# Will this change to a Trainium2 kernel pass its check?

The kernel runs 3 model parts in a row (sdxl, openelm, qwen317) on the 8 cores of one Trainium2 chip. It is written with Tile and Bass and kept as a source tree under src/, which a build step joins into one file. The check builds it, runs it in the instruction-level simulator with the race detector on, and compares the outputs with a reference. The source before the change passes.

## The change

~~~diff
--- a/src/common/order.py
+++ b/src/common/order.py
@@ -16,7 +16,7 @@
         self.take(10**6)
 def warm(k, count, cols=512, ps=None):
     ps = k.bank("warm", [P, 512]) if ps is None else ps
-    for _ in range(count * 4 // 3):
+    for _ in range(count):
         k.nc.tensor.matmul(ps[:, 0:cols], k.ident[:], k.zeros[:, 0:cols], start=True, stop=True)
 def after(tc, later, earlier, reason):
     info = mybir.DependencyInfo(mybir.DependencyClass.Sync, mybir.DependencyReason.DATA)
--- a/src/qwen317/ffn.py
+++ b/src/qwen317/ffn.py
@@ -9,13 +9,13 @@
     hT, hid, part = k.tile("q_hT_all"), k.tile("q_hid"), k.tile("q_part")
     rhs = lambda n: hT[:, :, 16 * n : 16 * n + 16]
     acts = [k.tile(f"q_act{n}") for n in range(6)]
-    meanwhile()
     reads = [hT, *(k.tile(f"q_w{n}{j}") for n in ("gate", "up") for j in range(6))]
     pipeline.hidden(k, "mm", reads, hid, P, cfg.KT, rhs, lambda i, n, cols: weight(k, i, n, cols), cfg.MTS, ACT.Silu, acts)
     down = lambda c, mt: k.tile(f"q_wdown{c}")[:, mt, :]
     pipeline.down(k, "mm", [hid, *(k.tile(f"q_wdown{c}") for c in range(4))], part, [part[:, c, :] for c in range(4)], lambda mt: hid[:, mt, :], down, len(cfg.MTS), 512)
     src = part[:].rearrange("p c n -> p (c n)").rearrange("p (j n) -> p j n", n=cfg.PIECE)
-    k.exchange.scatter("q_part_all", src, "R (S q) j c -> S (j q) R c")
+    k.exchange.scatter("q_part_all", src, "R (S q) j c -> S (j q) R c", hold="sent")
+    meanwhile()
 def finish(k):
     nc, got, y = k.nc, k.tile("q_part_all"), k.tile("q_y")
     ps = k.bank("wide", [P, cfg.PIECE])
--- a/src/schedule.py
+++ b/src/schedule.py
@@ -121,7 +121,7 @@
     q_inputs.residual(k)
     ffn.reduce(k, 0, ffn.begin(k, 0, "wide"))
     k.filler.drain()
-    k.exchange.open(["q_part_all", *LAST], held=0)
+    k.exchange.open(["q_part_all", *LAST], held=1)
 def qwen(k):
     resume(k, "q_ffn")
     k.arena.set_banks(tr=(0, 1), mm=(2, 3, 6, 7), bg=(4, 5), wide=(0, 1), warm=(4,))
~~~

## Review

The diff passes hold="sent" to k.exchange.scatter, moves meanwhile() behind it in src/qwen317/ffn.py, and raises held from 0 to 1 in src/schedule.py. Where are scatter, open, held and hold defined and used over the whole of src/?

~~~text
$ grep -rnE 'held|hold\b|hold=|exchange\.(open|scatter|close)|def (scatter|open|close)|meanwhile' src
src/sdxl/selfattn.py:71:    k.exchange.scatter("s_op_all", src, "R (S q) a c -> S (a q) R c", hold="sent")
src/sdxl/ckv.py:18:    k.exchange.gather("s_ckv_all", own[:].rearrange("p t c -> p (t c)"), "R p c -> S p R c", dst=k.tile("s_ckv_all")[:].rearrange("p r t c -> p r (t c)"), hold="sent")
src/sdxl/ffn.py:24:        k.exchange.gather(f"s_h3T_all{par}", own[:].rearrange("p k n -> p (k n)"), "R p c -> S p R c", hold="arrived" if par == 1 else None)
src/sdxl/ffn.py:44:    k.exchange.scatter(f"s_part_all{par}", part[:].rearrange("p j h c -> p (j h) c"), "R (S q) a c -> S (a q) R c", hold="arrived" if par == 1 else None)
src/qwen317/inputs.py:18:    rms_split(k, h[:], y[:], cfg.EPS, cfg.WIDTH, parts, "q_rms", meanwhile=lambda: k.filler.take(1))
src/qwen317/inputs.py:26:    k.exchange.gather("q_hT_all", hT[:].rearrange("p n q -> p (n q)"), "R p c -> S p R c", hold="arrived")
src/qwen317/ffn.py:8:def run(k, meanwhile):
src/qwen317/ffn.py:12:    meanwhile()
src/qwen317/ffn.py:18:    k.exchange.scatter("q_part_all", src, "R (S q) j c -> S (j q) R c")
src/schedule.py:41:    k.exchange.open(["s_kv_peer", "s_op_all", "s_ckv_all"], held=3)
src/schedule.py:69:    k.exchange.open(["s_h3T_all1", "s_h3T_all0", "s_part_all1"], held=2)
src/schedule.py:90:def openelm(k):
src/schedule.py:91:    k.exchange.open(["o_kvT_all", "o_h2T_all"], held=2)
src/schedule.py:109:    k.exchange.open(["o_part_all0", "o_part_all1", "q_hT_all", "s_part_all0", "s_y_all1"], held=2)
src/schedule.py:124:    k.exchange.open(["q_part_all", *LAST], held=0)
src/schedule.py:149:        k.exchange.close()
src/common/exchange.py:11:    def open(self, names, held):
src/common/exchange.py:14:        self.block = self.k.tc.collective(replica_groups=GROUPS, shared_outs=[t[:] for t in tiles], sems=len(names) + held)
src/common/exchange.py:17:    def close(self):
src/common/exchange.py:21:    def _broadcast(self, name, src, dst, hold=None, **form):
src/common/exchange.py:22:        dst, local = self.k.tile(name)[:] if dst is None else dst, self.local.pop() if hold else None
src/common/exchange.py:24:        self._wait(name, inc, local, self.k.nc.gpsimd.remote_dma_broadcast_local_sem_inc, src, dst, hold)
src/common/exchange.py:25:    def _wait(self, name, inc, local, local_inc, src, dst, hold):
src/common/exchange.py:26:        if hold:
src/common/exchange.py:28:        self.cc.wait_inc(self.sems[name], inc, acquire=[dst], block_collective=hold == "arrived")
src/common/exchange.py:29:    def gather(self, name, src, pattern, dst=None, hold=None):
src/common/exchange.py:30:        return self._broadcast(name, src, dst, hold, repeat=pattern)
src/common/exchange.py:31:    def scatter(self, name, src, pattern, dst=None, hold=None):
src/common/exchange.py:32:        return self._broadcast(name, src, dst, hold, rearrange=pattern)
src/common/norms.py:9:def layer_norm_pair(k, outs, xs, eps, tag, early=None, meanwhile=None):
src/common/norms.py:23:    if meanwhile:
src/common/norms.py:24:        meanwhile()
src/common/norms.py:25:def rms_split(k, out, x, eps, width, parts, tag, gain=None, meanwhile=None):
src/common/norms.py:38:    if meanwhile:
src/common/norms.py:39:        meanwhile()
src/openelm/inputs.py:21:    rms_split(k, h[:], ps[:], cfg.EPS, cfg.WIDTH, [(k.sums[32], slice(0, cfg.PIECE))], "o_rms1", k.tile("o_row_g_a")[:], meanwhile=lambda: k.filler.take(1))
src/openelm/attn.py:50:    rms_split(k, h2[:], out[:], cfg.EPS, cfg.WIDTH, [(k.sums[32], slice(0, cfg.PIECE))], "o_rms2", k.tile("o_row_g_m")[:], meanwhile=lambda: k.filler.take(1))
src/openelm/attn.py:52:    k.exchange.gather("o_h2T_all", hT[:].rearrange("p m c -> p (m c)"), "R p c -> S p R c", hold="arrived")
src/openelm/ffn.py:26:    k.exchange.scatter(f"o_part_all{half}", part[:], "R (S q) j c -> S (j q) R c", dst=k.tile(f"o_part_all{half}")[0:64, :, :], hold="arrived" if half == 0 else None)
src/openelm/qkv.py:33:    k.exchange.gather("o_kvT_all", kvT[:, 0:96], "R p c -> S p R c", hold="arrived")
~~~

The grep listed open, _broadcast and _wait in src/common/exchange.py and showed that hold is handled at lines 22 to 28, with held added to the semaphore count at line 14. What does hold="sent" do to the local semaphore and to the wait, and how are semaphores handed out?

~~~text
$ cat -n src/common/exchange.py | sed -n '1,60p'
1	from concourse import mybir
2	from concourse.replica_groups import get_cc_xor_peer_info
3	from src.common.core import CORES
4	GROUPS = [list(range(CORES))]
5	class Exchange:
6	    def __init__(self, k):
7	        self.k, self.block, self.cc, self.sems = k, None, None, {}
8	    def zero(self, names):
9	        for n in names:
10	            self.k.nc.gpsimd.memset(self.k.tile(n)[:], 0.0)
11	    def open(self, names, held):
12	        self.close()
13	        tiles = [self.k.tile(n) for n in names]
14	        self.block = self.k.tc.collective(replica_groups=GROUPS, shared_outs=[t[:] for t in tiles], sems=len(names) + held)
15	        self.cc = self.block.__enter__()
16	        self.sems, self.local = dict(zip(names, self.cc.sems)), list(self.cc.sems[len(names) :])
17	    def close(self):
18	        if self.block is not None:
19	            self.block.__exit__(None, None, None)
20	            self.block = None
21	    def _broadcast(self, name, src, dst, hold=None, **form):
22	        dst, local = self.k.tile(name)[:] if dst is None else dst, self.local.pop() if hold else None
23	        inc = self.cc.remote_dma_broadcast_einops(dst, src, remote_sem=self.sems[name], local_sem=local, **form)
24	        self._wait(name, inc, local, self.k.nc.gpsimd.remote_dma_broadcast_local_sem_inc, src, dst, hold)
25	    def _wait(self, name, inc, local, local_inc, src, dst, hold):
26	        if hold:
27	            self.sent = self.cc.wait_inc(local, local_inc, acquire_for_writing=[src], block_collective=True)
28	        self.cc.wait_inc(self.sems[name], inc, acquire=[dst], block_collective=hold == "arrived")
29	    def gather(self, name, src, pattern, dst=None, hold=None):
30	        return self._broadcast(name, src, dst, hold, repeat=pattern)
31	    def scatter(self, name, src, pattern, dst=None, hold=None):
32	        return self._broadcast(name, src, dst, hold, rearrange=pattern)
33	    def swap(self, name, src):
34	        dst, sem, local = self.k.tile(name)[:], self.sems[name], self.local.pop()
35	        for arm in self.k.tc.SwitchCoreId([mybir.EngineType.Pool], n=128):
36	            peer = get_cc_xor_peer_info(arm.logical, 1)
37	            engines = bin(peer.peer_dma_mask).count("1")
38	            self.cc.remote_dma(dst, src, remote_sem=sem, local_sem=local, pid=peer.peer_pid, routing_id=peer.peer_routing_id, dma_engine_mask=peer.peer_dma_mask)
39	        self._wait(name, engines, local, engines, src, dst, "arrived")
40	    def to_first(self, name, src):
41	        dst, sem = self.k.tile(name), self.sems[name]
42	        for arm in self.k.tc.SwitchCoreId([mybir.EngineType.Pool], n=128):
43	            rank = arm.logical % CORES
44	            if rank:
45	                peer = get_cc_xor_peer_info(arm.logical, rank)
46	                self.cc.remote_dma(dst[:, rank, :], src, remote_sem=sem, pid=peer.peer_pid, routing_id=peer.peer_routing_id, dma_engine_mask=peer.peer_dma_mask)
47	            else:
48	                peers = [get_cc_xor_peer_info(arm.logical + r, r) for r in range(1, CORES)]
49	                self.k.nc.gpsimd.tensor_copy(dst[:, 0, :], src)
50	                self.cc.wait_inc(sem, sum(bin(p.peer_dma_mask).count("1") for p in peers), acquire=[dst[:]])
~~~

src/common/exchange.py lines 22 to 28 show that hold="sent" pops one local semaphore, adds a wait acquiring src for writing with block_collective=True, and leaves the arrival wait with block_collective False. What do src/schedule.py lines 95 to 160 show of LAST, the meanwhile callable and the sends of that block?

~~~text
$ cat -n src/schedule.py | sed -n '88,165p'
88	    warm(k, 8)
89	    ffn.reduce(k, 1, y1)
90	def openelm(k):
91	    k.exchange.open(["o_kvT_all", "o_h2T_all"], held=2)
92	    k.arena.now = AT["o_in"]
93	    o_load.pad(k)
94	    k.stream.pump()
95	    k.nc.gpsimd.memset(k.tile("o_V")[:, :, :, 64:65], 1.0)
96	    o_inputs.run(k)
97	    at(k, "o_qkv")
98	    o_qkv.run(k)
99	    at(k, "o_kv")
100	    o_qkv.share_kv(k)
101	    resume(k, "o_attn")
102	    k.exchange.zero(["s_y_all1"])
103	    o_attn.attend(k)
104	    at(k, "o_wo")
105	    o_attn.project(k)
106	    k.filler.drain()
107	    warm(k, 14)
108	    resume(k, "o_ffn0")
109	    k.exchange.open(["o_part_all0", "o_part_all1", "q_hT_all", "s_part_all0", "s_y_all1"], held=2)
110	    ffn.send_out(k, 1)
111	    k.exchange.zero(LAST)
112	    o_ffn.critical(k, 0, "mm")
113	    ffn.send_parts(k, 0)
114	    k.stream.gate(k.exchange.sent)
115	    k.filler.add(o_ffn.background(k, 1, "bg"))
116	    k.filler.take(8)
117	    at(k, "o_red0")
118	    o_ffn.total(k, 0, "wide")
119	    at(k, "q_in")
120	    q_inputs.run(k)
121	    q_inputs.residual(k)
122	    ffn.reduce(k, 0, ffn.begin(k, 0, "wide"))
123	    k.filler.drain()
124	    k.exchange.open(["q_part_all", *LAST], held=0)
125	def qwen(k):
126	    resume(k, "q_ffn")
127	    k.arena.set_banks(tr=(0, 1), mm=(2, 3, 6, 7), bg=(4, 5), wide=(0, 1), warm=(4,))
128	    q_ffn.run(k, lambda: (ffn.send_out(k, 0), k.exchange.to_first("o_y_all0", k.tile("o_y0")[:])))
129	    o_ffn.total(k, 1, "bg")
130	    warm(k, 18)
131	    k.exchange.to_first("o_y_all1", k.tile("o_y1")[:])
132	    for par in (1, 0):
133	        ffn.store(k, par)
134	    o_ffn.store(k, 0)
135	    at(k, "q_out")
136	    q_ffn.finish(k)
137	    q_ffn.store(k)
138	    o_ffn.store(k, 1)
139	def run_all(tc, ins, outs):
140	    k = Core(tc, ins, outs)
141	    with tc.sbuf_pool(name="arena", bufs=1) as sbuf, tc.psum_pool(name="banks", bufs=1) as psum, tc.manual_schedule():
142	        k.arena = Arena(sbuf, psum, REGIONS + o_plan.REGIONS + q_plan.REGIONS)
143	        loads = {**load.weights(k), **o_load.weights(k), **q_load.weights(k)}
144	        k.stream = Stream(k, [(name, loads[name]) for name in LOADS])
145	        k.exchange, k.filler, k.sems = Exchange(k), Filler(), Sems(k)
146	        sdxl(k)
147	        openelm(k)
148	        qwen(k)
149	        k.exchange.close()
~~~

src/schedule.py line 128 shows that meanwhile is send_out(k, 0) and to_first of o_y0 into o_y_all0. Open hazards: their source bytes may be reused by q_hid, q_part or q_act tiles; a count may be shared; Pool order may block. Following the tile names of the diff into q_plan, does src/qwen317/plan.py place these?

~~~text
$ cat -n src/qwen317/plan.py | sed -n '1,60p'
1	from src.common.core import BF16, F32
2	from src.sdxl.plan import region
3	START = {"gate": ["o_attn"] + ["o_ffn0"] * 5, "up": ["o_ffn0"] * 3 + ["q_in"] * 3}
4	LOAD = {("up", j): "q_in" if j < 3 else "q_ffn" for j in range(6)}
5	REGIONS = [
6	    region("q_weigh", [2, 128], F32, "start", "q_in"),
7	    *[region(f"q_w{n}{j}", [3 if j < 5 else 1, 768], BF16, START[n][j], "q_ffn", LOAD.get((n, j))) for n in ("gate", "up") for j in range(6)],
8	    *[region(f"q_wdown{c}", [6, 512], BF16, ("q_in", "q_ffn")[c // 2], "q_ffn", "q_ffn") for c in range(4)],
9	    region("q_rms_small", [8], F32, "q_in", "q_in"),
10	    region("q_rms_sq", [384], BF16, "q_in", "q_in"),
11	    region("q_h", [384], BF16, "q_in", "q_in"),
12	    region("q_hT", [16, 16], BF16, "q_in", "q_ffn"),
13	    region("q_hT_all", [8, 256], BF16, "o_ffn0", "q_ffn"),
14	    region("q_x", [256], BF16, "q_in", "q_out"),
15	    *[region(f"q_act{n}", [128], BF16, "q_ffn", "q_ffn") for n in range(6)],
16	    region("q_hid", [6, 128], BF16, "q_ffn", "q_ffn"),
17	    region("q_part", [4, 512], BF16, "q_ffn", "end"),
18	    region("q_part_all", [8, 256], BF16, "q_in", "q_out"),
19	    region("q_y", [256], BF16, "q_out", "end"),
20	    region("q_y_all", [8, 256], BF16, "o_ffn0", "end"),
21	]
~~~

src/schedule.py line 128 names o_y0, o_y_all0 and send_out, and line 124 names LAST and held. Where over the whole of src/ are these tiles and the s_y tiles placed, written and read, and what is LAST?

~~~text
$ grep -rnE 'o_y|s_y|LAST|q_part|send_out|q_y\b|class Arena|def (at|resume|tile)\b' src
src/sdxl/selfattn.py:8:LAST = {2: 0, 4: 1}
src/sdxl/selfattn.py:65:            if n - 2 in LAST:
src/sdxl/selfattn.py:66:                finish(k, LAST[n - 2], outs)
src/sdxl/plan.py:85:    region("s_y1", [320], BF16, "s_red1", "o_red0"),
src/sdxl/plan.py:86:    region("s_y_all1", [8, 320], BF16, "o_attn", "q_out"),
src/sdxl/plan.py:87:    region("s_y0", [320], BF16, "q_in", "end"),
src/sdxl/plan.py:88:    region("s_y_all0", [8, 320], BF16, "o_ffn0", "end"),
src/sdxl/ffn.py:53:    got, y = k.tile(f"s_part_all{par}"), k.tile(f"s_y{par}")
src/sdxl/ffn.py:56:def send_out(k, par):
src/sdxl/ffn.py:57:    k.exchange.to_first(f"s_y_all{par}", k.tile(f"s_y{par}")[:])
src/sdxl/ffn.py:59:    every = k.tile(f"s_y_all{par}")
src/qwen317/inputs.py:7:    y, x = k.tile("o_y0"), k.tile("q_x")
src/qwen317/inputs.py:16:    nc, y, h, w = k.nc, k.tile("o_y0"), k.tile("q_h"), k.tile("q_weigh")
src/qwen317/plan.py:17:    region("q_part", [4, 512], BF16, "q_ffn", "end"),
src/qwen317/plan.py:18:    region("q_part_all", [8, 256], BF16, "q_in", "q_out"),
src/qwen317/plan.py:19:    region("q_y", [256], BF16, "q_out", "end"),
src/qwen317/ffn.py:9:    hT, hid, part = k.tile("q_hT_all"), k.tile("q_hid"), k.tile("q_part")
src/qwen317/ffn.py:18:    k.exchange.scatter("q_part_all", src, "R (S q) j c -> S (j q) R c")
src/qwen317/ffn.py:20:    nc, got, y = k.nc, k.tile("q_part_all"), k.tile("q_y")
src/schedule.py:28:LAST = ["s_y_all0", "o_y_all0", "o_y_all1", "q_y_all"]
src/schedule.py:29:def at(k, stage):
src/schedule.py:32:def resume(k, stage):
src/schedule.py:102:    k.exchange.zero(["s_y_all1"])
src/schedule.py:109:    k.exchange.open(["o_part_all0", "o_part_all1", "q_hT_all", "s_part_all0", "s_y_all1"], held=2)
src/schedule.py:110:    ffn.send_out(k, 1)
src/schedule.py:111:    k.exchange.zero(LAST)
src/schedule.py:124:    k.exchange.open(["q_part_all", *LAST], held=0)
src/schedule.py:128:    q_ffn.run(k, lambda: (ffn.send_out(k, 0), k.exchange.to_first("o_y_all0", k.tile("o_y0")[:])))
src/schedule.py:131:    k.exchange.to_first("o_y_all1", k.tile("o_y1")[:])
src/common/arena.py:39:class Arena:
src/common/arena.py:46:    def tile(self, name):
src/common/core.py:12:    def tile(self, name):
src/openelm/inputs.py:13:    y = k.tile("s_y1")
src/openelm/plan.py:51:    region("o_y0", [384], BF16, "o_red0", "q_out"),
src/openelm/plan.py:52:    region("o_y1", [384], BF16, "q_ffn", "end"),
src/openelm/plan.py:53:    *[region(f"o_y_all{h}", [8, 384], BF16, "o_ffn0", "end") for h in range(2)],
src/openelm/ffn.py:30:    k.nc.vector.tensor_add(k.tile(f"o_y{half}")[:], ps[:], k.tile("o_x1")[:])
src/openelm/ffn.py:32:    every, rows = k.tile(f"o_y_all{half}"), k.outs[1].rearrange("(h s q) n -> h q s n", h=2, s=8)
~~~

src/qwen317/plan.py line 17 keeps q_part to end, line 18 q_part_all to q_out; src/sdxl/plan.py line 87 keeps s_y0 to end and src/openelm/plan.py line 51 keeps o_y0 to q_out, so those lifetimes cover the later sends. From exchange.py line 27, where does lib/concourse implement wait_inc, block_collective and acquire_for_writing?

~~~text
$ grep -rnE 'block_collective|acquire_for_writing|def wait_inc|def collective|local_sem_inc' lib/concourse
(library or docs, not printed)
~~~

The grep pointed to lib/concourse/tile.py lines 607 to 806 for the waits of a collective, and to lib/concourse/open_sends.py line 656. What does the collective's contract in tile.py say of executing waits, send slots and sends left open at its end, which decides the Pool-order hazard?

~~~text
$ cat -n lib/concourse/tile.py | sed -n '630,709p'
(library or docs, not printed)
~~~

The same grep pointed to lib/concourse/tile.py lines 727 to 806 for wait_inc itself. What do those lines show of a wait that executes against one that only announces, and which later accesses each of them holds, for the scatter of q_part and the sends now behind it?

~~~text
$ cat -n lib/concourse/tile.py | sed -n '727,806p'
(library or docs, not printed)
~~~

The same grep pointed to lib/concourse/open_sends.py line 656, a message that names wait_inc with block_collective=True. What condition on sends left open raises it, given that the scatter in src/qwen317/ffn.py line 18 gains an executed wait while the to_first sends in src/common/exchange.py line 46 carry no local semaphore?

~~~text
$ cat -n lib/concourse/open_sends.py | sed -n '600,679p'
(library or docs, not printed)
~~~

tile.py lines 745 to 751 show that the executed wait holds this collective's later sends on Pool until the slot's count; the message at open_sends.py line 653 refuses a ring reset that may come while sends counted on their own local_sem still need the rings, where GpSimd has not on every path waited for their count. Still open: other Pool or PSUM work in q_ffn, and the slot count. What does src/qwen317/ffn.py show on either side of the moved calls?

~~~text
$ cat -n src/qwen317/ffn.py | sed -n '1,45p'
1	from src.common import pipeline
2	from src.common.core import ACT, P
3	from src.common.linear import chain
4	from src.qwen317 import config as cfg
5	def weight(k, which, n, cols):
6	    j, m = (n % 4, n // 4) if n < 12 else (4, n - 12) if n < 15 else (5, 0)
7	    return k.tile(f"q_w{('gate', 'up')[which]}{j}")[:, m, cols]
8	def run(k, meanwhile):
9	    hT, hid, part = k.tile("q_hT_all"), k.tile("q_hid"), k.tile("q_part")
10	    rhs = lambda n: hT[:, :, 16 * n : 16 * n + 16]
11	    acts = [k.tile(f"q_act{n}") for n in range(6)]
12	    meanwhile()
13	    reads = [hT, *(k.tile(f"q_w{n}{j}") for n in ("gate", "up") for j in range(6))]
14	    pipeline.hidden(k, "mm", reads, hid, P, cfg.KT, rhs, lambda i, n, cols: weight(k, i, n, cols), cfg.MTS, ACT.Silu, acts)
15	    down = lambda c, mt: k.tile(f"q_wdown{c}")[:, mt, :]
16	    pipeline.down(k, "mm", [hid, *(k.tile(f"q_wdown{c}") for c in range(4))], part, [part[:, c, :] for c in range(4)], lambda mt: hid[:, mt, :], down, len(cfg.MTS), 512)
17	    src = part[:].rearrange("p c n -> p (c n)").rearrange("p (j n) -> p j n", n=cfg.PIECE)
18	    k.exchange.scatter("q_part_all", src, "R (S q) j c -> S (j q) R c")
19	def finish(k):
20	    nc, got, y = k.nc, k.tile("q_part_all"), k.tile("q_y")
21	    ps = k.bank("wide", [P, cfg.PIECE])
22	    chain(nc, ps[:], ((k.ident[:], got[:, r, :]) for r in range(8)))
23	    nc.vector.tensor_add(y[:], ps[:], k.tile("q_x")[:])
24	    k.exchange.to_first("q_y_all", y[:])
25	def store(k):
26	    every, rows = k.tile("q_y_all"), k.outs[2].rearrange("(s q) n -> q s n", s=8)
27	    for j in range(8):
28	        engine = (k.nc.sync, k.nc.scalar, k.nc.gpsimd)[j % 3]
29	        engine.dma_start(out=rows[:, :, j * cfg.PIECE : (j + 1) * cfg.PIECE], in_=every[16 * j : 16 * j + 16, :, :])
~~~

The diff raises the slots asked for in src/schedule.py line 124 from 5 to 6, passed as sems= at src/common/exchange.py line 14. Where does lib/concourse/tile.py take the slots of a collective, and how many exist?

~~~text
$ grep -rnE 'CollectiveSemaphoreHandle|collective_sem|_slots\b|sems:|num_sems|max_sems' lib/concourse/tile.py
(library or docs, not printed)
~~~

src/qwen317/ffn.py lines 13 to 18 name q_hT_all, weights, q_hid, q_part, and not s_y0 or o_y0. The last grep pointed to lib/concourse/tile.py line 1478, a default of 8 slots, and lines 2110 to 2115, a ring. Which earlier tile's slot does the sixth slot repeat, and may it?

~~~text
$ cat -n lib/concourse/tile.py | sed -n '2090,2169p'
(library or docs, not printed)
~~~

tile.py lines 2124 to 2128 advance a ring of likely 8. From the opens in schedule.py, starts run 0, 6, 11-8=3, 7, 14-8=6; the sixth slot is place 11-8=3, that of s_y_all1 (7+4-8=3). Its wait (exchange.py line 50) is traced before the new open, whose ready signal waits it out by tile.py lines 760 to 761. Does the check confirm that nothing fires?

## Verdict

1. The change puts the sends of s_y0 and o_y0 behind the q_part scatter, gives that scatter a local slot (held=1), and cuts warm's matmul count.
2. Sources: ffn.py named neither s_y0 nor o_y0 between the two positions. sdxl/plan.py:87 holds s_y0 to end, openelm/plan.py:51 holds o_y0 to q_out, qwen317/plan.py:17 holds q_part to end. By these lifetimes the later reads find their data.
3. Completion of the scatter: Tile tracked it before; now exchange.py:27 runs a Pool wait for writers of q_part. The grep for q_part showed no later writer; the wait is traced right behind the send (exchange.py:23-27).
4. Pool order: the wait counts this core's own scatter, issued ahead of it. The q_part_all arrival stays a marker (exchange.py:28), so s_y_all0 and o_y_all0 sends wait for no peer's later send. No cycle was found.
5. Slots: five names plus one, one pop. The sixth place likely repeats s_y_all1's slot, raised by arrivals at core 0. Its wait is announced before the new open, and the ready signal waits it out (tile.py:760-761), so local increments come later. This risk weighs most; it likely comes out safe. The ring's length of 8 is the default at tile.py:1478; an override in src/ was not looked for, so this stays partly open.
6. warm: the matmuls use start=True; fewer repeats likely leave the values alone. Its callers' banks were not read in full.

Forecast: passes.

## The check

~~~text
tile_stack_sdxl_openelm_qwen317.py: 37 modules, 1467 lines
Relative error of output 0 in the simulator: 5.029e-03
Relative error of output 1 in the simulator: 6.229e-03
Relative error of output 2 in the simulator: 7.345e-03
1 passed
~~~

## What the pass rests on

The check passed with all three outputs, so the question about hazards is answered for this run, while its reason is not shown. The choice falls on held=1, which gives the q_part scatter a slot of its own for completions. Where does lib/concourse name a semaphore race?

~~~text
$ grep -rnE 'SemaphoreRace|semaphore race' lib/concourse
(library or docs, not printed)
~~~

The same choice rests on local_sem and remote_sem being different slots for one broadcast, at src/common/exchange.py line 23. Do any lines in lib/concourse/tile.py or bass.py refuse a send that names the same slot as both, before the simulator runs?

~~~text
$ grep -rnE 'local_sem.*(remote_sem|write_sem|differ|same)|(remote_sem|write_sem).*(is not|!=|==) ?local_sem|not both' lib/concourse
(library or docs, not printed)
~~~

The last grep showed no refusal of one slot for both uses: tile.py line 667 states the rule as the kernel's own duty. The grep before it pointed to lib/concourse/race_detector.pyi line 42. Does the stub say which events on a semaphore it reports as a SemaphoreRace?

~~~text
$ cat -n lib/concourse/race_detector.pyi | sed -n '1,80p'
(library or docs, not printed)
~~~

The stub declares the class SemaphoreRace at line 42 but does not say which events raise it, and tile.py line 667 leaves one slot for both uses to the kernel. Does the check report a semaphore race when the scatter at exchange.py line 23 counts its completions on q_part_all's arrival slot?

The q_part scatter counts its completions on a slot apart from the arrival slot of q_part_all (exchange.py lines 22 and 23). Line 27 counts on it to know that this core's send has read q_part. If both counts share one slot, increments of the peers' sends can make up the count before the core's own send is done, so the value the Pool wait sees no longer names its source.

~~~diff
--- a/src/common/exchange.py
+++ b/src/common/exchange.py
@@ -20,6 +20,7 @@
             self.block = None
     def _broadcast(self, name, src, dst, hold=None, **form):
         dst, local = self.k.tile(name)[:] if dst is None else dst, self.local.pop() if hold else None
+        local = self.sems[name] if name == "q_part_all" else local
         inc = self.cc.remote_dma_broadcast_einops(dst, src, remote_sem=self.sems[name], local_sem=local, **form)
         self._wait(name, inc, local, self.k.nc.gpsimd.remote_dma_broadcast_local_sem_inc, src, dst, hold)
     def _wait(self, name, inc, local, local_inc, src, dst, hold):
~~~

The check likely fails with a SemaphoreRace on the slot of q_part_all, at the Pool wait of src/common/exchange.py line 27, since arrivals and completions raise the same count.

~~~text
tile_stack_sdxl_openelm_qwen317.py: 37 modules, 1468 lines
E   concourse.bass_interp.WorkerRaceCondition: Worker process crashed during simulation: 1 (exit code 1), 2 (exit code 1), 3 (exit code 1), 4 (exit code 1), 5 (exit code 1), 6 (exit code 1), 7 (exit code 1), 8 (exit code 1)
E   Worker 1 raised bass_rust.SemaphoreRace: core 3 (I-3037) increments semaphore 114:collective_6_88 from 48 to 52 and is ordered neither after Pool (I-7678)'s wait for it >= 48 nor after core 0 (I-3037) (incremented it to 34), Pool (I-3037) (incremented it to 48), which that wait counted: on hardware it may land first and be what that wait saw instead.
E   (The other workers' errors are in this exception's `raised`, and on stderr.)
1 failed
~~~

## Why

The diff asks for one slot more (held=1, src/schedule.py line 124), and src/common/exchange.py line 22 pops it for the q_part scatter, so its completions are counted apart from q_part_all's arrivals. Line 27 makes Pool wait on that slot. The changed kernel passed. With completions counted on q_part_all's arrival slot instead, worker 1 raised SemaphoreRace: core 3's increment of collective_6_88 from 48 to 52 was ordered neither after Pool's wait for 48 nor after the increments which that wait counted. That run isolates the separate slot alone; no run isolated the lifetimes of s_y0 and o_y0, the slot likely shared with s_y_all1, or the lower warm count. In these runs, the q_part scatter held where q_part_all's slot counted arrivals alone, and failed where the scatter's completions were counted on it too.

Read before the verdict: src/common/exchange.py:1-60, src/schedule.py:88-165, src/qwen317/plan.py:1-60, lib/concourse/tile.py:630-709, lib/concourse/tile.py:727-806, lib/concourse/open_sends.py:600-679, src/qwen317/ffn.py:1-45, lib/concourse/tile.py:2090-2169.
